# Will this change to a Trainium2 kernel pass its check?

The kernel runs 3 model parts in a row (sana, mpt1b, qwenmoe) on the 8 cores of one Trainium2 chip. It is written with Tile and Bass and kept as a source tree under src/, which a build step joins into one file. The check builds it, runs it in the instruction-level simulator with the race detector on, and compares the outputs with a reference. The source before the change passes.

## The change

~~~diff
--- a/src/sana/order.py
+++ b/src/sana/order.py
@@ -68,16 +68,14 @@
     project.turn_query(k, 2)
     mix.attend(k, 2)
     project.turn_query(k, 3)
-    up.prepare(k)
     mix.turn(k, 2)
     mix.attend(k, 3)
-    up.finish(k)
     mix.turn(k, 3)
     ln_mid.put_means(k)
     next_mid.share_means(k)
 def mlp(k):
     acts.use(k, acts.GELU)
-    pe.warm(k, 26, 5)
+    pe.warm(k, 26, 3)
     out.step(k, 0)
     out.step(k, 1)
     ln_mid.turn(k, 0)
@@ -88,8 +86,10 @@
     out.step(k, 3)
     ln_mid.turn(k, 2)
     out.share(k, 2)
+    up.prepare(k)
     ln_mid.turn(k, 3)
     out.share(k, 3)
+    up.finish(k)
     ln_mid.root(k, 0)
     up.step(k, 0)
     ln_mid.root(k, 1)
--- a/src/sana/up.py
+++ b/src/sana/up.py
@@ -41,6 +41,8 @@
     wait(k, nc.tensor, "h2", t)
     acc = product(k, n, t, "h2T", "sana.wup", COL_PARTS)
     ut = b["ut"][:, t % 2, :]
+    if t == 0:
+        nc.vector.wait_ge(k.free[SIDE], BIAS + 2)
     nc.vector.wait_ge(k.sem("mid_p"), t + 1)
     if t >= 2:
         nc.vector.wait_ge(k.sem("up_h"), t - 1)
~~~

## Review

The diff moves up.prepare and up.finish from attention into mlp and adds a vector wait on k.free[SIDE] at BIAS + 2 in src/sana/up.py. What do prepare, finish and step do, and on which engines?

~~~text
$ cat -n src/sana/up.py | sed -n '1,80p'
1	from src.common.arena import SIDE
2	from src.common.exchange import wait
3	from src.common.kit import ACT, ALU, P
4	from src.common.outbox import post, turn_out
5	from src.common.pe import chain
6	from src.common.stream import filled
7	from src.sana.config import B_M, B_UP, BIAS, BLOCKS, BROW_PARTS, CHUNKS, COLS, F_UP, UP
8	from src.sana.dense import product
9	from src.sana.plan import COL_PARTS, COL_RESTS
10	def clear(k):
11	    k.nc.vector.memset(k.buf["hidR"][:], 0.0)
12	def prepare(k):
13	    nc, b, w = k.nc, k.buf, k.buf["sana.wup"]
14	    nc.vector.tensor_copy(b["bcol"][:], b["cols"][:, B_M : B_M + CHUNKS]).then_inc(k.sem("bcol"), 1)
15	    nc.tensor.wait_ge(k.sem("bcol"), 1)
16	    nc.tensor.wait_ge(filled(k, "sana.wup"), 16 * COL_PARTS)
17	    nc.tensor.wait_ge(k.sem("rest.sana.wup"), 16 * COL_RESTS)
18	    nc.tensor.wait_ge(k.free[SIDE], BIAS)
19	    bank = k.bank[SIDE][:, 0:COLS]
20	    for j in range(CHUNKS):
21	        g = j % 4
22	        row = b["bcol"][:, j : j + 1].to_broadcast([P, 32])
23	        last = nc.tensor.matmul(bank[32 * g : 32 * g + 32, :], row, w[:, j, :], start=j < 4, stop=j + 4 >= CHUNKS)
24	    last.then_inc(k.full[SIDE], 1)
25	    high, low = b["bpart"][:, 0, :], b["bpart"][:, 1, :]
26	    nc.scalar.wait_ge(k.full[SIDE], BIAS + 1)
27	    nc.scalar.activation(high, bank, ACT.Identity, scale=1 / 32).then_inc(k.sem("up_p"), 1)
28	    nc.vector.wait_ge(k.sem("up_p"), 1)
29	    nc.vector.scalar_tensor_tensor(low, bank, 1 / 32, high, ALU.mult, ALU.subtract).then_inc(k.free[SIDE], 1)
30	def finish(k):
31	    nc, b = k.nc, k.buf
32	    nc.tensor.wait_ge(k.sem("brow"), 16 * BROW_PARTS)
33	    nc.tensor.wait_ge(k.free[SIDE], BIAS + 1)
34	    pairs = [(b["ones"][:, :], b["bpart"][:, j, :]) for j in range(2)]
35	    pairs.append((b["ones"][0:1, :], b["brow"][0:1, B_UP : B_UP + COLS]))
36	    chain(nc, k.bank[SIDE][:, 0:COLS], pairs).then_inc(k.full[SIDE], 1)
37	    nc.scalar.wait_ge(k.full[SIDE], BIAS + 2)
38	    nc.scalar.copy(b["bvec"][:], k.bank[SIDE][:, 0:COLS]).then_inc(k.free[SIDE], 1)
39	def step(k, t):
40	    nc, b, n = k.nc, k.buf, UP + t
41	    wait(k, nc.tensor, "h2", t)
42	    acc = product(k, n, t, "h2T", "sana.wup", COL_PARTS)
43	    ut = b["ut"][:, t % 2, :]
44	    nc.vector.wait_ge(k.sem("mid_p"), t + 1)
45	    if t >= 2:
46	        nc.vector.wait_ge(k.sem("up_h"), t - 1)
47	    nc.vector.wait_ge(k.full[n % 4], n // 4 + 1)
48	    nc.vector.scalar_tensor_tensor(ut, acc, b["midr"][:, t : t + 1], b["bvec"][:], ALU.mult, ALU.add).then_inc(k.free[n % 4], 1)
49	    if t >= 2:
50	        m = F_UP[t - 2]
51	        nc.scalar.wait_ge(k.full[4 + m % 3], m // 3 + 1)
52	    nc.scalar.wait_ge(k.free[n % 4], n // 4 + 1)
53	    nc.scalar.activation(b["hs"][:, t % 2, 0:COLS], ut, ACT.Gelu_apprx_tanh).then_inc(k.sem("up_h"), 1)
54	def turn(k, t):
55	    nc, b = k.nc, k.buf
56	    m = F_UP[t]
57	    nc.tensor.wait_ge(k.sem("up_h"), t + 1)
58	    bank = turn_out(k, m, b["hs"][:, t % 2, :], BLOCKS)
59	    nc.vector.wait_ge(k.full[4 + m % 3], m // 3 + 1)
60	    nc.vector.tensor_copy(b["hidO"][:, t, :], bank[:, 0:256])
61	    nc.vector.tensor_copy(b["hidR"][0:24, t, :], bank[0:24, 256:384]).then_inc(k.free[4 + m % 3], 1)
62	    k.pool.wait_ge(k.free[4 + m % 3], m // 3 + 1)
63	    post(k, b["hidT"], b["hidO"], b["hidR"], "hid", t)
~~~

prepare takes bank SIDE after BIAS frees, multiplies there, reads it on scalar and vector; finish multiplies again and copies to bvec on scalar. Which lines of src/ use SIDE, BIAS, bcol, bpart, bvec or brow, so who shares the bank and its counts?

~~~text
$ grep -rnE 'SIDE\b|\bBIAS\b|bcol|bpart|bvec|"brow"|up_p\b' src
src/mpt1b/down.py:1:from src.common.arena import SIDE
src/mpt1b/down.py:47:    total = k.bank[SIDE][:, cols]
src/mpt1b/down.py:49:    nc.tensor.wait_ge(k.free[SIDE], REDUCE + piece)
src/mpt1b/down.py:50:    chain(nc, total, [(b["ident"][:, :], b["m.got"][:, i % 2, r, cols]) for r in range(8)]).then_inc(k.full[SIDE], 1)
src/mpt1b/down.py:51:    nc.vector.wait_ge(k.full[SIDE], REDUCE + piece + 1)
src/mpt1b/down.py:52:    nc.vector.tensor_tensor(b["m.ys"][:, i, cols], total, b["m.x1"][:, i, cols], op=ALU.add).then_inc(k.free[SIDE], 1)
src/mpt1b/down.py:53:    k.pool.wait_ge(k.free[SIDE], REDUCE + piece + 1)
src/mpt1b/attend.py:1:from src.common.arena import SIDE
src/mpt1b/attend.py:9:    nc.tensor.wait_ge(k.free[SIDE], TURN + i + 1)
src/mpt1b/qkv.py:2:from src.common.arena import SIDE
src/mpt1b/qkv.py:16:        nc.scalar.wait_ge(k.full[SIDE], TURN + i - 1)
src/mpt1b/qkv.py:34:    nc.tensor.wait_ge(k.free[SIDE], TURN + i)
src/mpt1b/qkv.py:35:    bank = k.bank[SIDE][:].bitcast(BF)
src/mpt1b/qkv.py:36:    flip(nc, bank, [b["m.qk"][:, i % 2, P * g : P * (g + 1)] for g in range(4)], b["ident"]).then_inc(k.full[SIDE], 1)
src/mpt1b/qkv.py:37:    nc.vector.wait_ge(k.full[SIDE], TURN + i + 1)
src/mpt1b/qkv.py:39:    nc.vector.tensor_copy(out, bank[:, 0:512].rearrange("p (g f) -> p g f", g=4)).then_inc(k.free[SIDE], 1)
src/qwenmoe/project.py:1:from src.common.arena import SIDE
src/qwenmoe/project.py:15:    k.nc.sync.wait_ge(k.free[SIDE], REDUCE + 1)
src/qwenmoe/rows.py:1:from src.common.arena import SIDE
src/qwenmoe/rows.py:47:    nc.tensor.wait_ge(k.free[SIDE], SQUARES)
src/qwenmoe/rows.py:48:    total = k.bank[SIDE][:, 0:1]
src/qwenmoe/rows.py:49:    chain(nc, total, [(tables.get(k, "same"), b["q.s2"][:, j : j + 1]) for j in range(2)]).then_inc(k.full[SIDE], 1)
src/qwenmoe/rows.py:50:    nc.vector.wait_ge(k.full[SIDE], SQUARES + 1)
src/qwenmoe/rows.py:51:    nc.vector.tensor_scalar(b["q.ms"][:], total[0:QKV_ROWS], 1.0 / DIM, EPS, ALU.mult, ALU.add).then_inc(k.free[SIDE], 1)
src/qwenmoe/rows.py:52:    k.pool.wait_ge(k.free[SIDE], SQUARES + 1)
src/sana/mix.py:1:from src.common.arena import SIDE
src/sana/mix.py:9:        nc.tensor.wait_ge(k.free[SIDE], STATE + 1)
src/sana/config.py:12:STATE, BIAS, SIDE_END = 2, 3, 5
src/sana/state.py:1:from src.common.arena import SIDE
src/sana/state.py:7:    nc, b, bank = k.nc, k.buf, k.bank[SIDE]
src/sana/state.py:10:    nc.tensor.wait_ge(k.free[SIDE], STATE)
src/sana/state.py:17:    last.then_inc(k.full[SIDE], 1)
src/sana/state.py:19:    nc.vector.wait_ge(k.full[SIDE], STATE + 1)
src/sana/state.py:24:    last.then_inc(k.free[SIDE], 1)
src/sana/plan.py:17:    "brow": ("keep", 1408, (1, BROW), BF),
src/sana/plan.py:32:    "bvec": ("work", 30464, (P, COLS), F32),
src/sana/plan.py:38:    "bcol": ("work", 30208, (P, CHUNKS), BF),
src/sana/plan.py:39:    "bpart": ("work", 31584, (P, 2, COLS), BF),
src/sana/ln_in.py:2:from src.common.arena import SIDE
src/sana/ln_in.py:19:            engine.wait_ge(k.free[SIDE], 1)
(75 lines in all)
~~~

The grep showed BIAS is 3 and SIDE_END is 5, and put bvec, bcol and bpart in the work region at 30464, 30208 and 31584; the list shows 40 of its 75 lines. Two of the diff's three hunks are in src/sana/order.py: what stands around the new and old positions, and what does SIDE meet later?

~~~text
$ cat -n src/sana/order.py | sed -n '40,119p'
40	    ln_in.turn(k, 0)
41	    ln_in.measure(k, 1)
42	    pe.warm(k, 20, 1)
43	    for t in range(4):
44	        project.keys(k, t)
45	        if t < 3:
46	            ln_in.normalize(k, t + 1)
47	            ln_in.turn(k, t + 1)
48	        if t == 2:
49	            ln_mid.share_means(k)
50	        if t < 2:
51	            ln_in.measure(k, t + 2)
52	        else:
53	            alibi.load(k, t - 2)
54	        project.values(k, t)
55	    consts.turn_vectors(k, 1)
56	    k.pool.wait_ge(k.sem("door"), 16)
57	    project.query(k, 0)
58	    state.gather(k)
59	    project.query(k, 1)
60	    project.turn_query(k, 0)
61	    mix.attend(k, 0)
62	    project.query(k, 2)
63	    mix.turn(k, 0)
64	    project.turn_query(k, 1)
65	    mix.attend(k, 1)
66	    project.query(k, 3)
67	    mix.turn(k, 1)
68	    project.turn_query(k, 2)
69	    mix.attend(k, 2)
70	    project.turn_query(k, 3)
71	    up.prepare(k)
72	    mix.turn(k, 2)
73	    mix.attend(k, 3)
74	    up.finish(k)
75	    mix.turn(k, 3)
76	    ln_mid.put_means(k)
77	    next_mid.share_means(k)
78	def mlp(k):
79	    acts.use(k, acts.GELU)
80	    pe.warm(k, 26, 5)
81	    out.step(k, 0)
82	    out.step(k, 1)
83	    ln_mid.turn(k, 0)
84	    out.share(k, 0)
85	    out.step(k, 2)
86	    ln_mid.turn(k, 1)
87	    out.share(k, 1)
88	    out.step(k, 3)
89	    ln_mid.turn(k, 2)
90	    out.share(k, 2)
91	    ln_mid.turn(k, 3)
92	    out.share(k, 3)
93	    ln_mid.root(k, 0)
94	    up.step(k, 0)
95	    ln_mid.root(k, 1)
96	    up.step(k, 1)
97	    up.turn(k, 0)
98	    ln_mid.root(k, 2)
99	    up.turn(k, 1)
100	    up.step(k, 2)
101	    ln_mid.root(k, 3)
102	    up.turn(k, 2)
103	    pe.warm(k, 8, 5)
104	    up.step(k, 3)
105	    up.turn(k, 3)
106	    alibi.make(k)
107	    acts.use(k, acts.LOG_EXP)
108	    pe.warm(k, 24, 5)
109	    down.step(k, 0)
110	    pe.warm(k, 10, 5)
111	    for t in range(1, 4):
112	        down.step(k, t)
~~~

The grep placed bcol, bpart and bvec in the work region of src/sana/plan.py. Which other tiles lie over bytes 30208 to 32000 of that region, and what else is near the tables?

~~~text
$ cat -n src/sana/plan.py | sed -n '1,80p'
1	import concourse.bass as bass
2	from src.common.kit import BF, F32, P
3	from src.common.stream import wide
4	from src.sana.config import BROW, CHUNKS, COLS, DIM, HEAD_COLS, ONES, REPEATED, TILES
5	CORE = ("core_a", "core_b", "hbm")
6	SHARDS = {
7	    "sana_w_o": (None, CORE), "sana_b_o": (CORE,), "sana_g_m": (CORE,),
8	    "sana_w_mup": (None, CORE), "sana_b_mup": (CORE,), "sana_w_mdown": (None, CORE), "sana_b_mdown": (CORE,),
9	}
10	BUFFERS = {
11	    "x": ("c", 0, (P, TILES, DIM), BF),
12	    "h": ("a", 0, (P, TILES, CHUNKS, P), BF),
13	    "mixT": ("b", 0, (P, TILES, CHUNKS, P), BF),
14	    "h2T": ("a", 0, (P, TILES, CHUNKS, P), BF),
15	    "hidT": ("b", 0, (P, TILES, CHUNKS, P), BF),
16	    **{f"y0_{t}": ("c", 4480 * t, (P, 8, COLS), BF) for t in range(TILES - 1)},
17	    "brow": ("keep", 1408, (1, BROW), BF),
18	    "bo": ("keep", 2560, (P, COLS), BF),
19	    "xres": ("keep", 4832, (P, TILES, COLS), BF),
20	    "x1": ("keep", 7072, (P, TILES, COLS), F32),
21	    "lnst": ("keep", 11552, (P, TILES, 5, 6), F32),
22	    "lnmv": ("keep", 12032, (P, TILES, 2), F32),
23	    "lntmp": ("keep", 12064, (P, TILES), F32),
24	    "lnr": ("keep", 12096, (P, TILES), F32),
25	    "midst": ("keep", 12128, (P, TILES, 1, 6), F32),
26	    "midgot": ("keep", 12224, (P, TILES, 8, 6), F32),
27	    "midmv": ("keep", 12992, (P, TILES, 2), F32),
28	    "midtmp": ("keep", 13024, (P, TILES), F32),
29	    "midr": ("keep", 13056, (P, TILES), F32),
30	    "midmean": ("keep", 1024, (P, TILES), F32),
31	    "mid0": ("keep", 1056, (P, TILES), F32),
32	    "bvec": ("work", 30464, (P, COLS), F32),
33	    "ut": ("work", 31584, (P, 2, COLS), F32),
34	    "midwg": ("work", 33824, (P, 8, 19), F32),
35	    "midws": ("work", 34432, (P, 19), F32),
36	    "midwm": ("work", 34528, (P, 19), F32),
37	    "midwb": ("work", 34624, (P, 19), F32),
38	    "bcol": ("work", 30208, (P, CHUNKS), BF),
39	    "bpart": ("work", 31584, (P, 2, COLS), BF),
40	    "kt": ("work", 0, (P, TILES, HEAD_COLS), BF),
41	    "vt": ("work", 2304, (P, TILES, HEAD_COLS), BF),
42	    "qs": ("work", 4608, (P, 2, HEAD_COLS), BF),
43	    "qT": ("work", 5760, (P, 3, TILES * P), BF),
44	    "saug": ("work", 8832, (P, 3, 132), BF),
45	    "den": ("work", 9632, (P, 2, 3, 4), F32),
46	    "rec": ("work", 9728, (P, 2, 3, 4), F32),
47	    "ms": ("work", 9824, (P, 2, HEAD_COLS), BF),
48	    "mixO": ("work", 10976, (P, TILES, 256), BF),
49	    "mixR": ("work", 13024, (32, TILES, P), BF),
50	    "zs": ("work", 14048, (P, 2, HEAD_COLS), BF),
51	    "h2O": ("work", 15200, (P, TILES, 256), BF),
52	    "h2R": ("work", 17248, (32, TILES, P), BF),
53	    "hs": ("work", 18272, (P, 2, HEAD_COLS), BF),
54	    "hidO": ("work", 19424, (P, TILES, 256), BF),
55	    "hidR": ("work", 21472, (32, TILES, P), BF),
56	    "ys": ("work", 22496, (P, TILES, COLS), BF),
57	}
58	def out_rows(k, t):
59	    return k.buf[f"y0_{t}"][:] if t < TILES - 1 else k.buf["x"][:, t, :].rearrange("p (r c) -> p r c", r=8)
60	def first_column(engine, core):
61	    first = core * HEAD_COLS - ((core + 1) >> 3) * REPEATED
62	    return engine.snap(first.with_bounds(min_val=0, max_val=DIM - HEAD_COLS))
63	def _heads(k, source, bias):
64	    def parts(slot):
65	        cols = bass.ds(k.head0, HEAD_COLS)
66	        rows = source[0:2176, cols].rearrange("(k p) c -> p k c", p=P)
67	        last = [(slot[0:ONES, 17, :], source[2176:DIM, cols]), (slot[ONES : ONES + 1, 17, :], bias[cols].unsqueeze(0))]
68	        return [(slot[:, 0:17, :], rows), *last]
69	    return parts
70	def clear_chunks(k):
71	    v, b = k.nc.vector, k.buf
72	    for name in ("sana.wk", "sana.wv", "sana.wq"):
73	        v.memset(b[name][ONES:P, 17, :], 0.0)
74	    v.memset(b["sana.wo"][0:REPEATED, 14, :], 0.0)
75	    for name in ("sana.wup", "sana.wdown"):
76	        v.memset(b[name][96:P, 17, :], 0.0)
77	    v.memset(b["h"][ONES:P, :, 17, :], 0.0).then_inc(k.sem("chunks"), 1)
78	    v.wait_ge(k.sem("chunks"), 1)
79	    v.memset(b["h"][ONES : ONES + 1, :, 17, :], 1.0).then_inc(k.sem("chunks"), 1)
80	def _by_core(source, rows):
~~~

plan.py lines 33 and 39 showed that bpart and ut start at the same byte 31584 of work. Which tiles of other files start in work from 28000 to 35999, and which lines define or call warm, whose argument the diff changes?

~~~text
$ grep -rnE '"work", (2[6-9]|3[0-9])[0-9]{3}|"work", [^0-9]|def warm|pe\.warm|SIDE_END|SIDE =|WARM|"bcol"\)|COLS =|^OUT|^UP|UP, ' src
src/mpt1b/down.py:6:from src.mpt1b.config import COLS, DOWN, DOWN_PARTS, F_UP, REDUCE, TILES
src/mpt1b/config.py:4:COLS = 256
src/mpt1b/config.py:9:UP = ((49, 50), (55, 56), (60, 61))
src/mpt1b/config.py:11:UP_PARTS, DOWN_PARTS = 4, (4, 4, 4, 4)
src/mpt1b/config.py:13:TURN, REDUCE, SIDE_END = 5, 9, 13
src/mpt1b/order.py:7:    pe.warm(k, 24, 5)
src/mpt1b/order.py:9:    pe.warm(k, 20, 5)
src/mpt1b/order.py:26:    pe.warm(k, 12, 8)
src/mpt1b/order.py:32:    pe.warm(k, 8, 8)
src/mpt1b/plan.py:28:    "mmidws": ("work", 34976, (P, CHUNKS), F32),
src/mpt1b/plan.py:29:    "mmidwm": ("work", 35040, (P, CHUNKS), F32),
src/mpt1b/plan.py:30:    "mmidwb": ("work", 35104, (P, CHUNKS), F32),
src/mpt1b/plan.py:31:    "mmidwg": ("work", 35168, (P, 8, CHUNKS), F32),
src/mpt1b/plan.py:32:    "mmidmean": ("work", 35680, (P, TILES), F32),
src/mpt1b/plan.py:46:    "m.qk": ("work", 32928, (P, 2, 512), BF),
src/mpt1b/plan.py:52:    "m.hid": ("work", 32928, (P, 2, 512), BF),
src/mpt1b/up.py:5:from src.mpt1b.config import F_UP, UP, UP_PARTS
src/qwenmoe/config.py:4:COLS = 256
src/qwenmoe/config.py:9:GROUP, PAIRS = 32, 8
src/qwenmoe/tables.py:3:from src.qwenmoe.config import GROUP, PAIRS, TOKENS, V_ROWS
src/qwenmoe/tables.py:4:WIDTHS = dict(eye=64, pick=GROUP, same=P, place=2 * P)
src/qwenmoe/project.py:5:from src.qwenmoe.config import ANGLE_PARTS, BIAS_PARTS, CHUNKS, COLS, GROUP, PROJECT, QK_ROWS, QKV_ROWS, RMS, ROWS, V_ROWS
src/qwenmoe/project.py:9:        source = i[f"qwenmoe_b_{name}"][:].unsqueeze(0).to_broadcast([GROUP, COLS])
src/qwenmoe/rows.py:8:from src.qwenmoe.config import CHUNKS, DIM, EPS, G_A, GROUP, QKV_ROWS, RMS, ROWS, SQUARES, SUM, TOKENS
src/qwenmoe/plan.py:4:from src.qwenmoe.config import CHUNKS, COLS, EXTRA, GROUP, PAIRS, PAST, PROJECT, QK_ROWS, QKV_ROWS, ROWS, TOKENS
src/qwenmoe/attend.py:6:from src.qwenmoe.config import F_MIX, F_PROBS, F_QUERY, GROUP, HEAD, KEYS, MIX, PAIRS, PAST, QK_ROWS, QKV_ROWS, SCALE, SCORE, V_ROWS
src/sana/config.py:4:HEADS, HEAD_COLS = 9, 288
src/sana/config.py:6:COLS = 280
src/sana/config.py:10:KV, QUERY, MIX, OUT, UP, DOWN, ACC_END = 0, 8, 12, 16, 20, 24, 28
src/sana/config.py:11:LN_IN, F_QUERY, F_MIX, F_MID, F_UP, FLIP_END = 0, (12, 14, 16, 17), (13, 15, 18, 19), (20, 21, 22, 23), (24, 25, 26, 27), 28
src/sana/config.py:12:STATE, BIAS, SIDE_END = 2, 3, 5
src/sana/config.py:14:B_UP, B_DOWN, BROW = 0, 280, 560
src/sana/order.py:42:    pe.warm(k, 20, 1)
src/sana/order.py:80:    pe.warm(k, 26, 5)
src/sana/order.py:103:    pe.warm(k, 8, 5)
src/sana/order.py:108:    pe.warm(k, 24, 5)
src/sana/order.py:110:    pe.warm(k, 10, 5)
src/sana/plan.py:32:    "bvec": ("work", 30464, (P, COLS), F32),
src/sana/plan.py:33:    "ut": ("work", 31584, (P, 2, COLS), F32),
src/sana/plan.py:34:    "midwg": ("work", 33824, (P, 8, 19), F32),
(56 lines in all)
~~~

The diff changes the last argument of pe.warm from 5 to 3 in front of out.step. What does warm do with that argument, which bank does it write, and does it wait on anything?

~~~text
$ cat -n src/common/pe.py | sed -n '1,50p'
1	from src.common.arena import SIDE
2	def chain(nc, out, pairs, first=True, close=True):
3	    for i, (lhsT, rhs) in enumerate(pairs):
4	        last = nc.tensor.matmul(out, lhsT, rhs, start=first and i == 0, stop=close and i == len(pairs) - 1)
5	    return last
6	def flip_by_products(nc, bank, blocks, ident):
7	    for j, block in enumerate(blocks):
8	        rows, w = block.shape[0], block.shape[1]
9	        last = nc.tensor.matmul(bank[0:w, 128 * j : 128 * j + rows], block, ident[0:rows, 0:rows], start=True, stop=True)
10	    return last
11	def flip(nc, bank, blocks, ident, pitch=128):
12	    for j, block in enumerate(blocks):
13	        rows, w = block.shape[0], block.shape[1]
14	        last = nc.tensor.transpose(bank[0:w, j * pitch : j * pitch + rows], block, ident[0:rows, 0:rows])
15	    return last
16	def warm(k, n, uses):
17	    k.nc.tensor.wait_ge(k.free[SIDE], uses)
18	    for _ in range(n):
19	        k.nc.tensor.matmul(k.bank[SIDE][:, 0:128], k.buf["ident"][:], k.buf["ident"][:], start=True, stop=True)
~~~

pe.py lines 16 to 19 showed warm waiting for free[SIDE] and then writing the first 128 columns of bank SIDE; no tile printed so far overlaps bcol to bpart from 26000 on except ut, though that list was cut. Which sana lines touch SIDE, bcol, bpart, bvec, brow, ut, up_p, cols or mid_p, complete?

~~~text
$ grep -rnE '\[SIDE\]|"bcol"|"bpart"|"bvec"|"brow"|"ut"|"up_p"|"cols"|"mid_p"|ACC_END|SIDE_END' src/sana
src/sana/mix.py:9:        nc.tensor.wait_ge(k.free[SIDE], STATE + 1)
src/sana/config.py:10:KV, QUERY, MIX, OUT, UP, DOWN, ACC_END = 0, 8, 12, 16, 20, 24, 28
src/sana/config.py:12:STATE, BIAS, SIDE_END = 2, 3, 5
src/sana/state.py:7:    nc, b, bank = k.nc, k.buf, k.bank[SIDE]
src/sana/state.py:10:    nc.tensor.wait_ge(k.free[SIDE], STATE)
src/sana/state.py:17:    last.then_inc(k.full[SIDE], 1)
src/sana/state.py:19:    nc.vector.wait_ge(k.full[SIDE], STATE + 1)
src/sana/state.py:24:    last.then_inc(k.free[SIDE], 1)
src/sana/plan.py:17:    "brow": ("keep", 1408, (1, BROW), BF),
src/sana/plan.py:32:    "bvec": ("work", 30464, (P, COLS), F32),
src/sana/plan.py:33:    "ut": ("work", 31584, (P, 2, COLS), F32),
src/sana/plan.py:38:    "bcol": ("work", 30208, (P, CHUNKS), BF),
src/sana/plan.py:39:    "bpart": ("work", 31584, (P, 2, COLS), BF),
src/sana/ln_in.py:19:            engine.wait_ge(k.free[SIDE], 1)
src/sana/dense.py:14:        nc.tensor.wait_ge(k.sem("brow"), 16 * BROW_PARTS)
src/sana/dense.py:15:        pairs.append((b["ones"][0:1, :], b["brow"][0:1, bias : bias + COLS]))
src/sana/dense.py:20:    row, at = k.buf["brow"], 0
src/sana/dense.py:22:        k.nc.gpsimd.dma_start(out=row[0:1, at : at + COLS], in_=k.ins[name][:].unsqueeze(0)).then_inc(k.sem("brow"), 16)
src/sana/up.py:14:    nc.vector.tensor_copy(b["bcol"][:], b["cols"][:, B_M : B_M + CHUNKS]).then_inc(k.sem("bcol"), 1)
src/sana/up.py:15:    nc.tensor.wait_ge(k.sem("bcol"), 1)
src/sana/up.py:18:    nc.tensor.wait_ge(k.free[SIDE], BIAS)
src/sana/up.py:19:    bank = k.bank[SIDE][:, 0:COLS]
src/sana/up.py:22:        row = b["bcol"][:, j : j + 1].to_broadcast([P, 32])
src/sana/up.py:24:    last.then_inc(k.full[SIDE], 1)
src/sana/up.py:25:    high, low = b["bpart"][:, 0, :], b["bpart"][:, 1, :]
src/sana/up.py:26:    nc.scalar.wait_ge(k.full[SIDE], BIAS + 1)
src/sana/up.py:27:    nc.scalar.activation(high, bank, ACT.Identity, scale=1 / 32).then_inc(k.sem("up_p"), 1)
src/sana/up.py:28:    nc.vector.wait_ge(k.sem("up_p"), 1)
src/sana/up.py:29:    nc.vector.scalar_tensor_tensor(low, bank, 1 / 32, high, ALU.mult, ALU.subtract).then_inc(k.free[SIDE], 1)
src/sana/up.py:32:    nc.tensor.wait_ge(k.sem("brow"), 16 * BROW_PARTS)
src/sana/up.py:33:    nc.tensor.wait_ge(k.free[SIDE], BIAS + 1)
src/sana/up.py:34:    pairs = [(b["ones"][:, :], b["bpart"][:, j, :]) for j in range(2)]
src/sana/up.py:35:    pairs.append((b["ones"][0:1, :], b["brow"][0:1, B_UP : B_UP + COLS]))
src/sana/up.py:36:    chain(nc, k.bank[SIDE][:, 0:COLS], pairs).then_inc(k.full[SIDE], 1)
src/sana/up.py:37:    nc.scalar.wait_ge(k.full[SIDE], BIAS + 2)
src/sana/up.py:38:    nc.scalar.copy(b["bvec"][:], k.bank[SIDE][:, 0:COLS]).then_inc(k.free[SIDE], 1)
src/sana/up.py:43:    ut = b["ut"][:, t % 2, :]
src/sana/up.py:44:    nc.vector.wait_ge(k.sem("mid_p"), t + 1)
src/sana/up.py:48:    nc.vector.scalar_tensor_tensor(ut, acc, b["midr"][:, t : t + 1], b["bvec"][:], ALU.mult, ALU.add).then_inc(k.free[n % 4], 1)
~~~

The same two earlier results left open whether tiles that start lower in work reach byte 30208. Which work tiles of src/ start at 15000 or above, or by an expression, and which lines of src/common or elsewhere name bank SIDE's counts at the ends of a layer?

~~~text
$ grep -rnE '\("work", (1[5-9][0-9]{3}|[23][0-9]{4}|[^0-9])|SIDE_END|SIDE, |SIDE =|"cols": ' src
src/mpt1b/config.py:13:TURN, REDUCE, SIDE_END = 5, 9, 13
src/mpt1b/plan.py:28:    "mmidws": ("work", 34976, (P, CHUNKS), F32),
src/mpt1b/plan.py:29:    "mmidwm": ("work", 35040, (P, CHUNKS), F32),
src/mpt1b/plan.py:30:    "mmidwb": ("work", 35104, (P, CHUNKS), F32),
src/mpt1b/plan.py:31:    "mmidwg": ("work", 35168, (P, 8, CHUNKS), F32),
src/mpt1b/plan.py:32:    "mmidmean": ("work", 35680, (P, TILES), F32),
src/mpt1b/plan.py:43:    "m.h2O": ("work", 15200, (P, TILES, COLS), BF),
src/mpt1b/plan.py:44:    "m.z": ("work", 24736, (P, 2, DIM), BF),
src/mpt1b/plan.py:45:    "m.gap": ("work", 24736, (P, 2, 384), F32),
src/mpt1b/plan.py:46:    "m.qk": ("work", 32928, (P, 2, 512), BF),
src/mpt1b/plan.py:52:    "m.hid": ("work", 32928, (P, 2, 512), BF),
src/mpt1b/plan.py:53:    "m.hidT": ("work", 16736, (P, TILES, 8, P), BF),
src/mpt1b/plan.py:70:    places = (narrow(6), narrow(7), ("work", 24736), narrow(0))
src/qwenmoe/plan.py:28:    "q.qm": ("work", 22880, (P, 4, PAIRS, PAIRS), BF),
src/qwenmoe/plan.py:29:    "q.new": ("work", 23392, (P, 4, GROUP), BF),
src/sana/config.py:12:STATE, BIAS, SIDE_END = 2, 3, 5
src/sana/plan.py:32:    "bvec": ("work", 30464, (P, COLS), F32),
src/sana/plan.py:33:    "ut": ("work", 31584, (P, 2, COLS), F32),
src/sana/plan.py:34:    "midwg": ("work", 33824, (P, 8, 19), F32),
src/sana/plan.py:35:    "midws": ("work", 34432, (P, 19), F32),
src/sana/plan.py:36:    "midwm": ("work", 34528, (P, 19), F32),
src/sana/plan.py:37:    "midwb": ("work", 34624, (P, 19), F32),
src/sana/plan.py:38:    "bcol": ("work", 30208, (P, CHUNKS), BF),
src/sana/plan.py:39:    "bpart": ("work", 31584, (P, 2, COLS), BF),
src/sana/plan.py:51:    "h2O": ("work", 15200, (P, TILES, 256), BF),
src/sana/plan.py:52:    "h2R": ("work", 17248, (32, TILES, P), BF),
src/sana/plan.py:53:    "hs": ("work", 18272, (P, 2, HEAD_COLS), BF),
src/sana/plan.py:54:    "hidO": ("work", 19424, (P, TILES, 256), BF),
src/sana/plan.py:55:    "hidR": ("work", 21472, (32, TILES, P), BF),
src/sana/plan.py:56:    "ys": ("work", 22496, (P, TILES, COLS), BF),
src/common/arena.py:5:ACC, FLIP, SIDE = (0, 1, 2, 3), (4, 5, 6), 7
src/common/consts.py:13:    "cols": ("keep", 512, (P, 120), F32),
src/common/consts.py:15:    "vecs0": ("work", 30208, (ROWS[0], P), BF),
src/common/consts.py:16:    "vecs1": ("work", 29952, (ROWS[1], P), BF),
src/common/consts.py:18:    "tables": ("work", 27808, (P, 260), F32),
~~~

The sana list is complete: state.py, mix.py and ln_in.py are the other SIDE users there, and dense.py line 14 also waits on brow. src/mpt1b/plan.py line 70 puts something of unknown length at 24736. Which src/common lines use SIDE or wait on fixed free or full counts that the move could disturb?

~~~text
$ grep -rnE 'SIDE|free\[|"bcol"|sem\("bcol|def filled|def product|full\[' src/common
src/common/arena.py:5:ACC, FLIP, SIDE = (0, 1, 2, 3), (4, 5, 6), 7
src/common/ln_rows.py:38:            nc.tensor.wait_ge(k.free[4 + m % 3], m // 3)
src/common/ln_rows.py:40:        flip(nc, bank, blocks, b["ident"]).then_inc(k.full[4 + m % 3], 1)
src/common/ln_rows.py:42:        engine.wait_ge(k.full[4 + m % 3], m // 3 + 1)
src/common/ln_rows.py:54:        last.then_inc(k.free[4 + m % 3], 1)
src/common/ln_rows.py:58:        k.nc.tensor.wait_ge(k.free[4 + m % 3], m // 3 + 1)
src/common/stream.py:12:def filled(k, name):
src/common/stream.py:18:            sp.wait_ge(k.full[after % 4], after // 4 + 1)
src/common/consts.py:2:from src.common.arena import SIDE
src/common/consts.py:66:    bank, n = k.bank[SIDE][:].bitcast(BF), ROWS[part]
src/common/consts.py:68:        nc.tensor.wait_ge(k.free[SIDE], part)
src/common/consts.py:69:    flip(nc, bank, [b[f"vecs{part}"][:, :]], b["ident"]).then_inc(k.full[SIDE], 1)
src/common/consts.py:70:    nc.vector.wait_ge(k.full[SIDE], part + 1)
src/common/consts.py:72:    nc.vector.tensor_copy(out, bank[:, 0:n]).then_inc(k.free[SIDE], 1)
src/common/ln_cols.py:44:    nc.vector.wait_ge(k.full[n % 4], n // 4 + 1)
src/common/ln_cols.py:46:    nc.vector.tensor_tensor(x1, acc[:, 0 : s.cols], before, op=ALU.add).then_inc(k.free[n % 4], 1)
src/common/ln_cols.py:49:        nc.vector.wait_ge(k.full[4 + m % 3], m // 3 + 1)
src/common/ln_cols.py:51:    nc.vector.wait_ge(k.free[n % 4], n // 4 + 1)
src/common/ln_cols.py:62:    nc.scalar.wait_ge(k.full[4 + m % 3], m // 3 + 1)
src/common/ln_cols.py:67:    last.then_inc(k.free[4 + m % 3], 1)
src/common/ln_cols.py:68:    k.pool.wait_ge(k.free[4 + m % 3], m // 3 + 1)
src/common/pe.py:1:from src.common.arena import SIDE
src/common/pe.py:17:    k.nc.tensor.wait_ge(k.free[SIDE], uses)
src/common/pe.py:19:        k.nc.tensor.matmul(k.bank[SIDE][:, 0:128], k.buf["ident"][:], k.buf["ident"][:], start=True, stop=True)
src/common/outbox.py:7:        k.nc.tensor.wait_ge(k.free[4 + m % 3], m // 3)
src/common/outbox.py:9:    flip_by_products(k.nc, bank, blocks, k.buf["ident"]).then_inc(k.full[4 + m % 3], 1)
~~~

The work list left open, among others, the place ("work", 24736) at line 70 of src/mpt1b/plan.py, which could reach bcol at 30208 or bpart at 31584. What lies there, and how long is it?

~~~text
$ cat -n src/mpt1b/plan.py | sed -n '20,80p'
20	    "mmidgot": ("keep", 16320, (P, TILES, 8, 6), F32),
21	    "mlnst": ("keep", 16896, (P, TILES, 4, 6), F32),
22	    "mlnmv": ("keep", 17184, (P, TILES, 2), F32),
23	    "mlntmp": ("keep", 17216, (P, TILES), F32),
24	    "mlnr": ("keep", 17248, (P, TILES), F32),
25	    "mmidmv": ("keep", 17280, (P, TILES, 2), F32),
26	    "mmidtmp": ("keep", 17312, (P, TILES), F32),
27	    "mmidr": ("keep", 17344, (P, TILES), F32),
28	    "mmidws": ("work", 34976, (P, CHUNKS), F32),
29	    "mmidwm": ("work", 35040, (P, CHUNKS), F32),
30	    "mmidwb": ("work", 35104, (P, CHUNKS), F32),
31	    "mmidwg": ("work", 35168, (P, 8, CHUNKS), F32),
32	    "mmidmean": ("work", 35680, (P, TILES), F32),
33	    "m.max": ("keep", 17376, (P, 6), F32),
34	    "m.sum": ("keep", 17408, (P, 6), F32),
35	    "m.inv": ("keep", 17440, (P, 6), F32),
36	    "m.qkT": ("work", 0, (P, 4, TILES * P), BF),
37	    "m.v": ("work", 3072, (P, TILES, COLS), BF),
38	    "m.s": ("work", 4608, (P, 2, 384), F32),
39	    "m.p": ("work", 7680, (P, 2, 384), BF),
40	    "m.pT": ("work", 9216, (P, 2, 384), BF),
41	    "m.mixO": ("work", 10976, (P, TILES, COLS), BF),
42	    "m.zs": ("work", 14048, (P, 2, COLS), BF),
43	    "m.h2O": ("work", 15200, (P, TILES, COLS), BF),
44	    "m.z": ("work", 24736, (P, 2, DIM), BF),
45	    "m.gap": ("work", 24736, (P, 2, 384), F32),
46	    "m.qk": ("work", 32928, (P, 2, 512), BF),
47	}
48	MLP_BUFFERS = {
49	    "m.part": ("b", 0, (P, TILES, DIM), BF),
50	    "m.got": ("ring", NARROW, (P, 2, 8, COLS), BF),
51	    "m.ys": ("work", 12512, (P, TILES, COLS), BF),
52	    "m.hid": ("work", 32928, (P, 2, 512), BF),
53	    "m.hidT": ("work", 16736, (P, TILES, 8, P), BF),
54	}
55	def out_rows(k, i):
56	    return k.buf[f"m.h2T{i}"][:].rearrange("p c f -> p (c f)").rearrange("p (r c) -> p r c", r=8)
57	def _chunks(source):
58	    return lambda slot: [(slot[:, :, 0 : source.shape[1]], source.rearrange("(c p) n -> p c n", p=P))]
59	def _pieces(source, n):
60	    width = source.shape[1] // n
61	    rows = source.rearrange("(c p) n -> p c n", p=P)
62	    return lambda slot: [(slot[:, :, width * j : width * (j + 1)], rows[:, :, width * j : width * (j + 1)]) for j in range(n)]
63	def loads(k):
64	    i, square, more, w = k.ins, (CHUNKS, COLS), (CHUNKS, COLS + 2), k.ins["mpt1b_w_up"]
65	    places = {"v": (10, None), "q": (0, sana.KV + 6), "k": (1, sana.KV + 7), "o": (11, None)}
66	    first = [(f"m.w{n}", narrow(j), more if n == "o" else square, _chunks(i[f"mpt1b_w_{n}"][:, :]), after) for n, (j, after) in places.items()]
67	    free = (sana.QUERY + 3, sana.OUT + 3, sana.OUT + 3, sana.UP + 3)
68	    up = [(f"m.up{j}", narrow(2 + j), (4, MID), _pieces(w[512 * j : 512 * (j + 1), :], UP_PARTS), free[j]) for j in range(4)]
69	    w = i["mpt1b_w_down"]
70	    places = (narrow(6), narrow(7), ("work", 24736), narrow(0))
71	    free = (sana.DOWN + 3, sana.DOWN + 3, V[1], QK[2])
72	    down = [(f"m.down{j}", places[j], (2, DIM), _pieces(w[COLS * j : COLS * (j + 1), :], DOWN_PARTS[j]), free[j]) for j in range(4)]
73	    return first, up, down
~~~

The sana grep named state.py lines 7 to 24 as the SIDE user whose free count the warm at 3 now relies on. Which engines read or write bank SIDE there, and does the third free increment cover each of those reads?

~~~text
$ cat -n src/sana/state.py | sed -n '1,30p'
1	from src.common.arena import SIDE
2	from src.common.kit import ALU
3	from src.sana.config import GROUPS, KV, STATE, TILES
4	def clear(k):
5	    k.nc.vector.memset(k.buf["saug"][:], 0.0)
6	def gather(k):
7	    nc, b, bank = k.nc, k.buf, k.bank[SIDE]
8	    for n in (KV + 6, KV + 7):
9	        nc.tensor.wait_ge(k.free[n % 4], n // 4 + 1)
10	    nc.tensor.wait_ge(k.free[SIDE], STATE)
11	    for g, w in GROUPS:
12	        cols = slice(128 * g, 128 * g + w)
13	        for out, right in ((bank[0:w, 129 * g : 129 * g + w], None), (bank[0:w, 129 * g + 128 : 129 * g + 129], b["ones"][:, 0:1])):
14	            for t in range(TILES):
15	                rhs = b["vt"][:, t, cols] if right is None else right
16	                last = nc.tensor.matmul(out, b["kt"][:, t, cols], rhs, start=t == 0, stop=t == TILES - 1)
17	    last.then_inc(k.full[SIDE], 1)
18	    nc.vector.wait_ge(k.sem("cast"), 2)
19	    nc.vector.wait_ge(k.full[SIDE], STATE + 1)
20	    for g, w in GROUPS:
21	        state, ksum = bank[0:w, 129 * g : 129 * g + w], bank[0:w, 129 * g + 128 : 129 * g + 129]
22	        nc.vector.tensor_tensor(b["saug"][0:w, g, 0:w], state, b["smask"][0:w, 0:w], op=ALU.mult)
23	        last = nc.vector.tensor_scalar(b["saug"][0:w, g, 128:132], b["smask"][0:w, 128:132], ksum, None, ALU.mult)
24	    last.then_inc(k.free[SIDE], 1)
~~~

The sana grep named dense.py lines 14 to 22, where brow is waited for and loaded and where product, called by up.py line 42, likely stands. Which waits does product make before it reads the wup weights, and where is brow's load issued?

~~~text
$ cat -n src/sana/dense.py | sed -n '1,40p'
1	from src.common.kit import P
2	from src.common.pe import chain
3	from src.common.stream import filled
4	from src.sana.config import BROW_PARTS, CHUNKS, COLS
5	from src.sana.plan import COL_RESTS, OUT_RESTS
6	def product(k, n, t, source, weight, parts, bias=None, repeated=False):
7	    nc, b = k.nc, k.buf
8	    x, w = b[source], b[weight]
9	    nc.tensor.wait_ge(filled(k, weight), 16 * parts)
10	    nc.tensor.wait_ge(k.sem("rest." + weight), 16 * (OUT_RESTS if repeated else COL_RESTS))
11	    nc.tensor.wait_ge(k.free[n % 4], n // 4)
12	    pairs = [(x[:, t, c, :], w[:, c, :]) for c in range(CHUNKS)]
13	    if bias is not None:
14	        nc.tensor.wait_ge(k.sem("brow"), 16 * BROW_PARTS)
15	        pairs.append((b["ones"][0:1, :], b["brow"][0:1, bias : bias + COLS]))
16	    acc = k.bank[n % 4][:, 0 : w.shape[2]]
17	    chain(nc, acc, pairs).then_inc(k.full[n % 4], 1)
18	    return acc
19	def load_rows(k):
20	    row, at = k.buf["brow"], 0
21	    for name in ("sana_b_mup", "sana_b_mdown"):
22	        k.nc.gpsimd.dma_start(out=row[0:1, at : at + COLS], in_=k.ins[name][:].unsqueeze(0)).then_inc(k.sem("brow"), 16)
23	        at += COLS
24	    source = k.ins["sana_b_o"][:].unsqueeze(0).to_broadcast([P, COLS])
25	    k.nc.gpsimd.dma_start(out=k.buf["bo"][:], in_=source).then_inc(k.sem("bo"), 16)
~~~

dense.py lines 9 to 18 showed product waiting for filled and rest of the weights but brow's wait sitting under a bias; load_rows issues brow on gpsimd, its caller not shown. state.py line 24 gives the third free increment on vector after its bank reads. mpt1b/plan.py lines 67 to 72 load m.down2 at 24736 after V[1], later value unread. Does the changed kernel pass the check?

## Verdict

1. The change moves up.prepare and up.finish behind out.share(2) and out.share(3), lowers the first mlp warm from 5 to 3, and adds a vector wait for free[SIDE] 5 in step 0.
2. Bank SIDE: BIAS is 3. Vector reads the state (state.py 19-24), then raises free[SIDE] to 3. Warm at 3 (pe.py 17) follows that. Warm and prepare both write from the tensor engine, in order. Closed.
3. Counts: vector adds the fourth (up.py 29), tensor waits for it (33), scalar adds the fifth after full BIAS + 2 (37-38). The increments are ordered; later warms at 5 come after finish. Closed.
4. Heaviest risk: bpart and ut both start at 31584 (plan.py 33, 39), and step 0 reads bvec. Formerly warm at 5 held the tensor engine, and so product and vector, behind finish. Now the vector wait for 5 follows the tensor reads of bpart and the scalar write of bvec, and precedes the ut write. Step 1 runs later on vector. Closed.
5. Order: prepare's tensor waits need bcol, the weights and free 3, all emitted earlier; finish likewise. product also needs the wup fill. No cycle appears in these lines.
6. m.z and m.down2 start at 24736; their order against sana tiles is unchanged. Still open: waits inside ln_cols.py and mix.py that might have leaned on the old position; likely harmless.

Forecast: passes.

## The check

~~~text
tile_stack_sana_mpt1b_qwenmoe.py: 46 modules, 1913 lines
Relative error of output 0 in the simulator: 2.824e-03
Relative error of output 1 in the simulator: 4.236e-03
Relative error of output 2 in the simulator: 5.108e-03
1 passed
~~~

## What the pass rests on

The changed kernel passed. Its safety rests most on the new vector wait in step 0 for free[SIDE] at BIAS + 2, but the neighbouring mid_p wait might order scalar's bvec copy as well. Which lines increment mid_p or call the root step, and on which engine?

~~~text
$ grep -rnE '_p"|mid_p|def root|def turn|root\(' src/common/ln_cols.py
58:def turn(k, s, i, z, main, rest=None):
69:def root(k, s, i):
77:    inverse_root_on_pool(k, b[s.tag + "r"][:, i : i + 1], square).then_inc(k.sem("mid_p"), 1)
~~~

ln_cols.py line 62 was seen with a scalar wait, lines 44, 49 and 51 with vector ones and line 68 with one of pool, in the file where the root step likely stands. Which engine's work lies between scalar's bvec copy and vector's first ut write, and could it order them without the new wait?

~~~text
$ cat -n src/common/ln_cols.py | sed -n '36,115p'
36	    nc.vector.tensor_copy(high, mean[:, 0:chunks]).then_inc(sem, 1)
37	    nc.vector.wait_ge(sem, s.means + 3)
38	    nc.vector.tensor_copy(back[:, 0:chunks], high).then_inc(sem, 1)
39	    nc.vector.wait_ge(sem, s.means + 4)
40	    nc.vector.tensor_tensor(low, mean[:, 0:chunks], back[:, 0:chunks], op=ALU.subtract).then_inc(sem, 1)
41	def center(k, s, i, n, acc, before, first, x1, z):
42	    nc, b = k.nc, k.buf
43	    mean = b[s.tag + "mean"][:, i : i + 1]
44	    nc.vector.wait_ge(k.full[n % 4], n // 4 + 1)
45	    nc.vector.tensor_reduce(mean, acc[:, s.cols : s.cols + 2], AX.X, ALU.add).then_inc(k.sem("mid_c"), 1)
46	    nc.vector.tensor_tensor(x1, acc[:, 0 : s.cols], before, op=ALU.add).then_inc(k.free[n % 4], 1)
47	    if i >= 2:
48	        m = s.flips[i - 2]
49	        nc.vector.wait_ge(k.full[4 + m % 3], m // 3 + 1)
50	    nc.vector.wait_ge(k.sem("mid_c"), s.tiles + i + 1)
51	    nc.vector.wait_ge(k.free[n % 4], n // 4 + 1)
52	    nc.vector.tensor_scalar(z[:, i % 2, 0 : s.cols], x1, mean, first, ALU.subtract, ALU.subtract).then_inc(k.sem("mid_z"), 1)
53	def share(k, s, i, x1):
54	    nc, b, sem = k.nc, k.buf, k.sem("mid_s")
55	    stats(nc, b[s.tag + "st"][:, i], x1, s.cols).then_inc(sem, 1)
56	    k.pool.wait_ge(sem, s.tiles + i + 1)
57	    gather_rows(k, b[s.tag + "got"][:, i], b[s.tag + "st"][:, i, 0, :], arrival(k, s.tag, i))
58	def turn(k, s, i, z, main, rest=None):
59	    nc, m = k.nc, s.flips[i]
60	    nc.tensor.wait_ge(k.sem("mid_z"), s.tiles + i + 1)
61	    bank = turn_out(k, m, z[:, i % 2, :], s.blocks)
62	    nc.scalar.wait_ge(k.full[4 + m % 3], m // 3 + 1)
63	    for g, w in enumerate(s.blocks):
64	        out = main[:, 128 * g : 128 * g + 128] if g < 2 else rest
65	        gain = k.buf["cols"][0:w, s.gain + g : s.gain + g + 1]
66	        last = nc.scalar.activation(out, bank[0:w, 128 * g : 128 * g + 128], ACT.Identity, scale=gain)
67	    last.then_inc(k.free[4 + m % 3], 1)
68	    k.pool.wait_ge(k.free[4 + m % 3], m // 3 + 1)
69	def root(k, s, i):
70	    nc, b, v = k.nc, k.buf, k.sem("mid_v")
71	    mv, square = b[s.tag + "mv"], b[s.tag + "tmp"][:, i : i + 1]
72	    nc.vector.wait_ge(arrival(k, s.tag, i), 16)
73	    nc.vector.bn_aggr(mv[:, i, :], b[s.tag + "got"][:, i].rearrange("p r s -> p (r s)")).then_inc(v, 1)
74	    nc.vector.wait_ge(v, 2 * (s.tiles + i) + 1)
75	    nc.vector.tensor_scalar(square, mv[:, i, 1:2], EPS[0], None, ALU.add).then_inc(v, 1)
76	    k.pool.wait_ge(v, 2 * (s.tiles + i) + 2)
77	    inverse_root_on_pool(k, b[s.tag + "r"][:, i : i + 1], square).then_inc(k.sem("mid_p"), 1)
~~~

ln_cols.py line 77 showed mid_p raised by pool, and line 68 that pool had waited on scalar's flip copies, emitted before finish, so those lines order nothing after scalar's bvec copy. The warm now asks for 3. Without the wait in step 0, does anything unread still order the copy before vector's read of bvec?

The vector wait for free[SIDE] at BIAS + 2 in step 0 orders scalar's copy into bvec, at the end of finish, before vector reads bvec. The tensor count full[n % 4] covers bpart's last reads, since product follows finish's chain on that engine, but it does not cover the scalar copy. mid_p comes from pool, whose wait at ln_cols.py line 68 concerns scalar work ahead of finish. Without the wait the write and the read of bvec should be unordered, and the race detector should report RaceCondition, even where the copy likely ends first.

~~~diff
--- a/src/sana/up.py
+++ b/src/sana/up.py
@@ -41,8 +41,6 @@
     wait(k, nc.tensor, "h2", t)
     acc = product(k, n, t, "h2T", "sana.wup", COL_PARTS)
     ut = b["ut"][:, t % 2, :]
-    if t == 0:
-        nc.vector.wait_ge(k.free[SIDE], BIAS + 2)
     nc.vector.wait_ge(k.sem("mid_p"), t + 1)
     if t >= 2:
         nc.vector.wait_ge(k.sem("up_h"), t - 1)
~~~

The build succeeds and the simulator's race detector stops the run with a RaceCondition between scalar's write of bvec and vector's read of it in up.step; wrong values or a deadlock are less likely.

~~~text
tile_stack_sana_mpt1b_qwenmoe.py: 46 modules, 1911 lines
E   concourse.bass_interp.WorkerRaceCondition: Worker process crashed during simulation: 1 (exit code 1), 2 (exit code 1), 3 (exit code 1), 4 (exit code 1), 5 (exit code 1), 6 (exit code 1), 7 (exit code 1)
E   Worker 1 raised bass_rust.RaceCondition: Single-core race (core 0)
E   READ(timed_kernel/bvec_125) without proper synchronization with prior op WRITE(timed_kernel/bvec_125) which is Activation instruction #86, but this READ is only synchronized with Activation instructions through #85.
E   Prior Instruction I-1284 : ACT TensorCopy wait:S[full7]>=5 out=[dt.float32@timed_kernel/bvec_125_set:[[280, 128], [1, 280]]] in=[dt.float32@bank7_set:[[512, 128], [1, 280]]]  update:S[free7]++1 layer=timed_kernel
E   Current Instruction I-1313 : DVE TensorScalarPtr wait:S[full0]>=6 out=[dt.float32@timed_kernel/ut_126_set:[[560, 128], [1, 280]]] in=[dt.float32@bank0_set:[[512, 128], [1, 280]], dt.float32@timed_kernel/midr_122_set:[[4, 128], [1, 1]], dt.float32@timed_kernel/bvec_125_set:[[280, 128], [1, 280]]] op0=AluOpType.mult reverse0=False op1=AluOpType.add reverse1=False apply_transpose=False is_tensor_scalar_addr=False is_scalar_tensor_tensor=True is_tensor_tensor_scan=False negate_second_output=False  update:S[free0]++1 layer=timed_kernel
E   Prior WRITE AP: PhysicalAccessPattern(ap=[[280, 128], [1, 280]], offset=0, dtype=dt.float32, dynamic_ap_info=None, memref='timed_kernel/bvec_125', memsetref='timed_kernel/bvec_125_set', shape_register=None, bass_ap=None)
E   Current READ AP: PhysicalAccessPattern(ap=[[280, 128], [1, 280]], offset=0, dtype=dt.float32, dynamic_ap_info=None, memref='timed_kernel/bvec_125', memsetref='timed_kernel/bvec_125_set', shape_register=None, bass_ap=None)
E   Shadow view of prior WRITE:916
E   Shadow view of current READ:916
E   Prior Instruction Traceback:
E     File "test_sim_stack_sana_mpt1b_qwenmoe.py", line 1161, in test_tile_stack_sana_mpt1b_qwenmoe
E       _rtest()
E     File "test_sim_stack_sana_mpt1b_qwenmoe.py", line 867, in test_tile_stack_sana_mpt1b_qwenmoe
E       _ret = tile_stack_sana_mpt1b_qwenmoe_kernel(tc, ins, outs)
E     File "src/main.py:8, in tile_stack_sana_mpt1b_qwenmoe_kernel
E       schedule__run(tc, ins, outs)
E     File "src/schedule.py:43, in schedule__run
E       sana_order__mlp(k)
E     File "src/sana/order.py:92, in sana_order__mlp
E       sana_up__finish(k)
E     File "src/sana/up.py:38, in sana_up__finish
E       nc.scalar.copy(b["bvec"][:], k.bank[common_arena__SIDE][:, 0:sana_config__COLS]).then_inc(k.free[common_arena__SIDE], 1)
E   Current Instruction Traceback:
E     File "test_sim_stack_sana_mpt1b_qwenmoe.py", line 1161, in test_tile_stack_sana_mpt1b_qwenmoe
E       _rtest()
E     File "test_sim_stack_sana_mpt1b_qwenmoe.py", line 867, in test_tile_stack_sana_mpt1b_qwenmoe
E       _ret = tile_stack_sana_mpt1b_qwenmoe_kernel(tc, ins, outs)
E     File "src/main.py:8, in tile_stack_sana_mpt1b_qwenmoe_kernel
E       schedule__run(tc, ins, outs)
E     File "src/schedule.py:43, in schedule__run
E       sana_order__mlp(k)
E     File "src/sana/order.py:94, in sana_order__mlp
E       sana_up__step(k, 0)
E     File "src/sana/up.py:48, in sana_up__step
E       nc.vector.scalar_tensor_tensor(ut, acc, b["midr"][:, t : t + 1], b["bvec"][:], common_kit__ALU.mult, common_kit__ALU.add).then_inc(k.free[n % 4], 1)
E   caused by RuntimeError: in instruction I-1313: OpDebugInfo(OpDebugInfoData { op_name: None, tensorizer_id: None, filename: Some("tile_stack_sana_mpt1b_qwenmoe.py"), lineno: Some(1629), bass_funcname: Some("sana_up__step"), kernel_name: Some("test_tile_stack_sana_mpt1b_qwenmoe:timed_kernel"), 
E   (The other workers' errors are in this exception's `raised`, and on stderr.)
1 failed
~~~

## Why

In src/sana/up.py, finish ends with scalar's copy into bvec, which raises free[SIDE] to 5. Before the change, tensor's warm at 5 in order.py stood between finish and step 0, so vector, waiting on product's full count, came after the copy. The change lowers that warm to 3 and puts finish behind it; step 0 now makes vector wait for free[SIDE] at 5. With that wait removed, the race detector reported RaceCondition: vector's read of bvec at line 48 against scalar's write at line 38. No run isolates the lowered warm count, or whether the old order rested on the warm alone.

In the two passing versions, a wait for free[SIDE] at 5, on tensor or on vector, stood between scalar's copy and vector's first read of bvec; the version with neither there raced.

Read before the verdict: src/sana/up.py:1-80, src/sana/order.py:40-119, src/sana/plan.py:1-80, src/common/pe.py:1-50, src/mpt1b/plan.py:20-80, src/sana/state.py:1-30, src/sana/dense.py:1-40.
